# Will this change to a Trainium2 kernel pass its check?

The kernel runs 3 model parts in a row (tinyllama, hgrn, minicpm2) on the 8 cores of one Trainium2 chip. It is written with Tile and Bass and kept as a source tree under src/, which a build step joins into one file. The check builds it, runs it in the instruction-level simulator with the race detector on, and compares the outputs with a reference. The source before the change passes.

## The change

~~~diff
--- a/src/minicpm2/ffn.py
+++ b/src/minicpm2/ffn.py
@@ -16,7 +16,7 @@
     return [
         Load(w_down, strips(w_down[:, 0 : HID_TILES - 1, :], rows(src[0:full, :]), 3) + strips(w_down[SKIP:P, HID_TILES - 1, :], src[full:HID, :], 3)),
     ]
-def run(kit):
+def run(kit, meanwhile):
     nc = kit.nc
     gate, up = kit.kept.pop("m_w_gu")
     x1 = kit.kept["m_x1"]
@@ -40,6 +40,7 @@
     nc.scalar.activation(act[:], both[:, 0], ACT.Silu)
     nc.vector.tensor_mul(hid[:], act[:], both[:, 1])
     down(kit, kit.kept.pop("m_w_down"), hid)
+    meanwhile()
 def down(kit, w_down, hid):
     nc = kit.nc
     last, got = kit.take("m_last"), kit.boxes.next(0, B, KT)
--- a/src/schedule.py
+++ b/src/schedule.py
@@ -38,8 +38,7 @@
         with tc.manual_schedule(engines={PE, POOL}):
             first_loads(kit)
             first_layer(kit)
-            second_layer(kit)
-            third_layer(kit)
+            third_layer(kit, second_layer(kit))
 def first_loads(kit):
     push = kit.stream.push
     push(t_embed.loads(kit))
@@ -97,25 +96,20 @@
     t_ffn.close(kit, 1)
     h_enter.send(kit, 1)
     h_enter.send_sums(kit, 1)
-    h_oproj.run(kit, 0)
     push(m_ffn.loads(kit) + m_qkv.loads(kit) + m_oproj.loads(kit), after=project(kit, 1))
-    behind = h_ffn.gate_up(kit, 0)
-    behind.held = True
-    up = behind.steps()
-    steps.run(up[:2])
-    h_oproj.run(kit, 1)
-    behind.held = False
-    behind.send()
-    steps.run(up[2:])
-    ahead = h_ffn.gate_up(kit, 1)
-    up = ahead.steps()
+    for c in range(COUNT):
+        h_oproj.run(kit, c)
+    behind, ahead = (h_ffn.gate_up(kit, c) for c in range(COUNT))
+    steps.run(behind.steps()[:2])
     m_setup.blanks(kit)
-    steps.run(up)
-    with kit.tc.issue_after(ahead.made.ins):
+    steps.run(ahead.steps())
+    steps.run(behind.steps()[2:])
+    with kit.tc.issue_after(behind.made.ins):
         m_qkv.double(kit)
-    for c in range(COUNT):
-        steps.run(h_ffn.down(kit, c).steps())
+    rest = h_ffn.down(kit, 0).steps()
+    steps.run(h_ffn.down(kit, 1).steps())
     m_qkv.enter(kit)
+    return rest
 def project(kit, c):
     groups = h_project.steps(kit, c)
     first = groups[0]()
@@ -123,16 +117,15 @@
     steps.run(groups[1:])
     h_oproj.send(kit, c, after=kept)
     return first
-def third_layer(kit):
+def third_layer(kit, rest):
     done = Outputs(kit)
-    toks = [done.turn(c, kit.kept["h_y"][c]) for c in range(COUNT)]
     outputs.store_kept(kit, 0, kit.outs[0])
     kit.stream.push(m_cache.value_loads(kit) + m_ffn.down_loads(kit), after=m_qkv.run(kit))
     m_attention.scores(kit)
     m_attention.mix(kit)
-    mark = m_oproj.run(kit, meanwhile=lambda: outputs.store_kept(kit, 1, kit.outs[0]))
+    mark = m_oproj.run(kit, meanwhile=lambda: steps.run(rest))
     for c in range(COUNT):
-        done.store(c, toks[c], kit.outs[1], after=mark)
-    m_ffn.run(kit)
+        done.store(c, done.turn(c, kit.kept["h_y"][c]), kit.outs[1], after=mark)
+    m_ffn.run(kit, meanwhile=lambda: outputs.store_kept(kit, 1, kit.outs[0]))
     m_close.run(kit)
 
~~~

## Review

The change moves the second-layer down steps for index 0 of range(COUNT) into the third layer and reorders gate_up steps. What does src/schedule.py contain before the change, in its first eighty lines, for the layer order and the kit?

~~~text
$ cat -n src/schedule.py | sed -n '1,80p'
1	from src.common import boxes, consts, outputs, steps, workspace
2	from src.common.arena import Arena
3	from src.common.banks import Banks
4	from src.common.chunks import COUNT
5	from src.common.evac import Evac
6	from src.common.exchange import Line
7	from src.common.kit import Kit
8	from src.common.outputs import Outputs
9	from src.common.stream import Stream
10	from src.common.types import PE, POOL
11	from src.hgrn import enter as h_enter
12	from src.hgrn import ffn as h_ffn
13	from src.hgrn import oproj as h_oproj
14	from src.hgrn import plan as h_plan
15	from src.hgrn import project as h_project
16	from src.hgrn import vectors as h_vectors
17	from src.minicpm2 import attention as m_attention
18	from src.minicpm2 import cache as m_cache
19	from src.minicpm2 import close as m_close
20	from src.minicpm2 import ffn as m_ffn
21	from src.minicpm2 import oproj as m_oproj
22	from src.minicpm2 import plan as m_plan
23	from src.minicpm2 import qkv as m_qkv
24	from src.minicpm2 import setup as m_setup
25	from src.tinyllama import attention as t_attention
26	from src.tinyllama import embed as t_embed
27	from src.tinyllama import ffn as t_ffn
28	from src.tinyllama import oproj as t_oproj
29	from src.tinyllama import plan as t_plan
30	from src.tinyllama import qkv as t_qkv
31	from src.tinyllama import vectors as t_vectors
32	def run(tc, ins, outs):
33	    plan = [*consts.PLAN, *workspace.PLAN, *boxes.PLAN, *outputs.PLAN, *t_plan.PLAN, *h_plan.PLAN, *m_plan.PLAN]
34	    with tc.sbuf_pool(name="arena", bufs=1) as sbuf, tc.psum_pool(name="banks", bufs=1) as psum:
35	        arena = Arena(sbuf, plan)
36	        mail = boxes.Boxes(arena)
37	        kit = Kit(tc, tc.nc, ins, outs, arena, Banks(psum), Stream(tc), mail, Line(tc, mail.all()))
38	        with tc.manual_schedule(engines={PE, POOL}):
39	            first_loads(kit)
40	            first_layer(kit)
41	            second_layer(kit)
42	            third_layer(kit)
43	def first_loads(kit):
44	    push = kit.stream.push
45	    push(t_embed.loads(kit))
46	    kit.start()
47	    push(t_embed.small_loads(kit) + t_qkv.loads(kit))
48	    kit.find_core()
49	    push(t_oproj.loads(kit))
50	def vectors(kit):
51	    t_vectors.add(kit)
52	    h_vectors.add(kit)
53	    m_setup.vectors(kit)
54	    return kit.vectors.loads()
55	def first_layer(kit):
56	    push = kit.stream.push
57	    t_qkv.double_key(kit)
58	    t_embed.run(kit)
59	    t_qkv.run(kit)
60	    loads = t_ffn.loads(kit)
61	    push(vectors(kit) + m_cache.key_loads(kit) + loads[:4])
62	    t_attention.start(kit)
63	    t_attention.scores(kit, 2)
64	    t_attention.scores(kit, 1)
65	    t_attention.mix(kit, 2)
66	    t_attention.scores(kit, 0)
67	    t_attention.mix(kit, 1)
68	    t_oproj.send(kit, 1)
69	    t_attention.mix(kit, 0)
70	    t_oproj.send(kit, 0)
71	    kit.vectors.finish()
72	    h_project.biases(kit)
73	    m_setup.matrices(kit)
74	    evac = Evac(kit.nc)
75	    m_cache.turn_keys(kit, evac, range(0, 6))
76	    for c in range(COUNT):
77	        t_oproj.run(kit, c)
78	    m_cache.turn_keys(kit, evac, range(6, 12))
79	    wave = t_ffn.gate_up(kit, 0).wave_steps(4)
80	    mark = wave[0]()
~~~

Lines 33 to 37 of src/schedule.py build the arena, the banks and the line before the manual schedule opens. What do gate_up and down of src/hgrn/ffn.py allocate?

~~~text
$ cat -n src/hgrn/ffn.py | sed -n '1,80p'
1	from src.common import glu, norms
2	from src.common.stream import Load
3	from src.common.types import CORES, P
4	from src.common.weights import Weights, rows, zipped
5	from src.hgrn.config import D, HID_TILES, KT, OWN, OWNERS
6	def loads(kit):
7	    kit.kept["h_w_gu"] = pair = [Weights(kit, f"h_w_{name}", KT, 1) for name in ("gate", "up")]
8	    return zipped(*[w.loads((0, rows(kit.ins[f"hgrn_w_m{name}"]))) for w, name in zip(pair, ("gate", "up"))])
9	def down_loads(kit):
10	    tile = kit.take("h_w_down.0")
11	    kit.kept["h_w_down"] = Weights(kit, "h_w_down", CORES * len(HID_TILES), 1, [tile])
12	    return [Load(tile, ((tile[:], rows(kit.ins["hgrn_w_mdown"][:, kit.own_clipped(OWN, D)])),))]
13	def gate_up(kit, c):
14	    gx_all, ss_all = kit.kept["h_feed"][c]
15	    rstd, hid = kit.take(f"h_rstd{c}"), kit.take(f"h_hid{c}")
16	    factors = norms.Factors(kit, ss_all[0:OWNERS], f"h_rstd_col{c}", rstd, D)
17	    feed = [(k, gx_all[:, k // 2, k % 2, :]) for k in range(KT)]
18	    return glu.GateUp(kit, feed, kit.kept["h_w_gu"], HID_TILES, factors, hid, box(kit, c))
19	def box(kit, c):
20	    return kit.boxes.hidden(c)
21	def down(kit, c):
22	    y = kit.take(f"h_y{c}")
23	    kit.kept.setdefault("h_y", []).append(y)
24	    return glu.Down(kit, box(kit, c), kit.kept["h_w_down"], HID_TILES, kit.kept["h_x1"][c][:], y[:])
~~~

Line 23 of src/hgrn/ffn.py appends h_y in call order, and down(0) is still built first; the box is kit.boxes.hidden(c). What does GateUp in src/common/glu.py take from the banks and send, and when, at construction or inside steps?

~~~text
$ cat -n src/common/glu.py | sed -n '1,80p'
1	from src.common import norms
2	from src.common.matmul import accumulate
3	from src.common.types import ACT, P
4	class GateUp:
5	    def __init__(self, kit, feed, weights, tiles, factors, hid, box=None):
6	        self.kit, self.feed, self.weights, self.tiles, self.factors, self.hid = kit, feed, weights, tiles, factors, hid
7	        self.box = box
8	        self.waiting, self.held = [], False
9	    def steps(self):
10	        return [lambda i=i: self.tile(i) for i in range(len(self.tiles))]
11	    def wave_steps(self, parts):
12	        return [*[lambda n=n: self.wave(n, parts) for n in range(parts)], self.settle]
13	    def wave(self, n, parts):
14	        nc, t = self.kit.nc, self.hid.shape[-1]
15	        if n == 0:
16	            self.banks = [self.kit.bank("acc", [P, 2, t]) for _ in self.tiles]
17	            self.factors.sums()
18	        lo, hi = len(self.feed) * n // parts, len(self.feed) * (n + 1) // parts
19	        done = []
20	        for ps, first in zip(self.banks, self.tiles):
21	            for at, (k, x) in enumerate(self.feed[lo:hi], lo):
22	                for half, w in enumerate(self.weights):
23	                    last = at == len(self.feed) - 1
24	                    done.append(nc.tensor.matmul(ps[:, half, :], w.at(k, first, P), x, start=at == half == 0, stop=last, skip_group_check=True))
25	        if n == 0:
26	            self.factors.spread()
27	        return done[0]
28	    def settle(self):
29	        late = None
30	        for i, ps in enumerate(self.banks):
31	            now = self.halves(i, ps)
32	            late and late()
33	            late = now
34	        late()
35	    def tile(self, i):
36	        nc, lo, t = self.kit.nc, self.tiles[i], self.hid.shape[-1]
37	        if i == 0:
38	            self.factors.sums()
39	        ps = self.kit.bank("acc", [P, 2, t])
40	        for half, w in enumerate(self.weights):
41	            done = accumulate(nc, ps[:, half, :], [(w.at(k, lo, P), x) for k, x in self.feed])
42	        if i == 0:
43	            self.factors.spread()
44	        self.halves(i, ps)()
45	        return done
46	    def send(self):
47	        while self.waiting:
48	            i = self.waiting.pop(0)
49	            self.kit.line.gather(self.box[:, :, i : i + 2, :], self.hid[:, i : i + 2, :])
50	    def halves(self, i, ps):
51	        nc, t = self.kit.nc, self.hid.shape[-1]
52	        both, act = self.kit.glu_work(t)
53	        nc.vector.tensor_mul(both[:], ps[:], self.factors.out[:].unsqueeze(1).to_broadcast([P, 2, t]))
54	        nc.scalar.activation(act[:], both[:, 0, :], ACT.Silu)
55	        def join():
56	            self.made = nc.vector.tensor_mul(self.hid[:, i, :], act[:], both[:, 1, :])
57	            if self.box is not None and i % 2:
58	                self.waiting.append(i - 1)
59	                self.held or self.send()
60	        return join
61	def parts(kit, name, hid, w_down, part):
62	    tiles = range(hid.shape[1])
63	    def group(s):
64	        cols = [(2 * s + j) * P for j in range(2)]
65	        return [(lambda bank, j=j: bank[:, j, :], [(w_down.at(i, col, P), hid[:, i, :]) for i in tiles]) for j, col in enumerate(cols)]
66	    groups = [(group(s), part[:, s]) for s in range(part.shape[1])]
67	    kit.pipeline.run(name, groups, [P, 2, hid.shape[-1]], [hid, *w_down.tiles], kit.boxes.hid)
68	def close(kit, got, x1, out):
69	    nc = kit.nc
70	    ps = kit.bank("tr", list(x1.shape))
71	    for r in range(got.shape[1]):
72	        nc.tensor.matmul(ps[:].rearrange("p j t -> p (j t)"), kit.consts.ident[:], got[:, r].rearrange("p j t -> p (j t)"), start=r == 0, stop=r == got.shape[1] - 1)
73	    return nc.vector.tensor_add(out, ps[:], x1)
74	class Down:
75	    def __init__(self, kit, box, w_down, tiles, x1, out):
76	        self.kit, self.box, self.w, self.tiles, self.x1, self.out = kit, box, w_down, tiles, x1, out
77	        self.arrived = {}
78	    def steps(self):
79	        pairs = range(0, len(self.tiles), 2)
80	        return [*[lambda i=i: self.pair(i) for i in pairs], self.leave]
~~~

With a box, GateUp queues each pair of tiles in the join that halves returns, lines 55 to 59 of src/common/glu.py, and send, lines 46 to 49, gathers the queued pairs, at once unless held is set; the change therefore alters the order of gathers and receipts. How do Down.pair and Down.leave wait for arrivals?

~~~text
$ cat -n src/common/glu.py | sed -n '80,120p'
80	        return [*[lambda i=i: self.pair(i) for i in pairs], self.leave]
81	    def pair(self, first):
82	        nc, t, last = self.kit.nc, self.out.shape[-1], len(self.tiles)
83	        if first == 0:
84	            self.ps = self.kit.bank("acc", [P, 2, t])
85	        for r in range(self.box.shape[1]):
86	            for i in range(first, min(first + 2, last)):
87	                for j in range(2):
88	                    begin, end = first == r == i == j == 0, r == self.box.shape[1] - 1 and i == last - 1
89	                    lhsT = self.w.at(r * last + i, j * P, P)
90	                    done = nc.tensor.matmul(self.ps[:, j, :], lhsT, self.box[:, r, i, :], start=begin, stop=end, skip_group_check=True)
91	                    self.arrived.setdefault(first // 2, done)
92	    def leave(self):
93	        self.kit.nc.vector.tensor_add(self.out, self.ps[:], self.x1)
~~~

Down.pair reads the box directly on the tensor engine, lines 85 to 91, with no explicit wait in this class, and leave reads the bank and x1. How does Line.gather in src/common/exchange.py order the sends and let the receiver wait for them?

~~~text
$ cat -n src/common/exchange.py | sed -n '1,80p'
1	from src.common.stream import SYNC
2	from src.common.types import CORES
3	CHIP = [list(range(CORES))]
4	MOVES = 48
5	SPREAD = "R p j t -> S p R j t"
6	DEAL = "R p S j t -> S p R j t"
7	ROWS = "R p d t -> S (R p) d t"
8	class Line:
9	    def __init__(self, tc, boxes):
10	        self.tc = tc
11	        with tc.collective(replica_groups=CHIP, shared_outs=boxes, sems=MOVES, stream="line") as self.cc:
12	            self.cc.wait_entry_barrier(synchronizes=boxes)
13	            self.free = list(self.cc.sems)
14	    def gather(self, dst, src, pattern=SPREAD, after=None):
15	        self._move(dst, src, after, repeat=pattern)
16	    def scatter(self, dst, src, pattern=DEAL):
17	        self._move(dst, src, None, rearrange=pattern)
18	    def _move(self, dst, src, after, **form):
19	        sem = self.free.pop(0)
20	        inc = self.cc.remote_dma_broadcast_einops(dst, src, remote_sem=sem, **form)
21	        if after is not None:
22	            self.tc.add_manual_dep(self.cc.last_trigger.ins, after.ins.name, SYNC, reason="leave the DMA engines to the others")
23	        self.cc.wait_inc(sem, inc, acquire=[dst])
~~~

Each move takes its own semaphore from the free list, lines 19 to 23 of src/common/exchange.py, so a count cannot be met by another move there. A remote write into a reused box region has no handshake in those lines. How does src/common/boxes.py place the boxes and reuse them?

~~~text
$ cat -n src/common/boxes.py | sed -n '1,80p'
1	from src.common.arena import Buf, each
2	from src.common.chunks import BLOCK, COUNT, STARTS, T, TOKENS, WIDTHS
3	from src.common.types import BF16, CORES, P
4	HID_TILES = 4
5	PLAN = [
6	    *[b for i in range(2) for b in each(f"box{i}", (P, CORES, 2, T), BF16, "start", "end")],
7	    *[b for i in range(2) for b in each(f"row_box{i}", (CORES, 2, T), BF16, "start", "end")],
8	    Buf("hid_box", (P, CORES * HID_TILES * TOKENS), BF16, "start", "end"),
9	]
10	class Boxes:
11	    def __init__(self, arena):
12	        self.wide = [[arena.take(f"box{i}{c}") for i in range(2)] for c in range(COUNT)]
13	        self.rows = [[arena.take(f"row_box{i}{c}") for i in range(2)] for c in range(COUNT)]
14	        self.hid = arena.take("hid_box")
15	        self.turn, self.row_turn = [0] * COUNT, [0] * COUNT
16	    def all(self):
17	        pairs = [box for kind in (self.wide, self.rows) for pair in kind for box in pair]
18	        return [box[:] for box in (*pairs, self.hid)]
19	    def next(self, c, width=None, parts=2):
20	        box = self.wide[c][self.turn[c] % 2]
21	        self.turn[c] += 1
22	        width = width or WIDTHS[c]
23	        flat = box[:].rearrange("p r j t -> p (r j t)")
24	        return flat[:, 0 : CORES * parts * width].rearrange("p (r j t) -> p r j t", r=CORES, j=parts)
25	    def next_row(self, c):
26	        box = self.rows[c][self.row_turn[c] % 2]
27	        self.row_turn[c] += 1
28	        return box[:]
29	    def outputs(self):
30	        n = CORES * 2 * P
31	        flat = [self.hid[0:BLOCK, i * n : (i + 1) * n] for i in range(self.hid.shape[1] // n)]
32	        return [x.rearrange("p (r f) -> p r f", r=CORES) for x in flat]
33	    def spare(self, c):
34	        n = CORES * 2
35	        return self.hid[:, n * STARTS[c] : n * (STARTS[c] + WIDTHS[c])].rearrange("p (r j t) -> p r j t", r=CORES, j=2)
36	    def hidden(self, c):
37	        n = CORES * HID_TILES
38	        return self.hid[:, n * STARTS[c] : n * (STARTS[c] + WIDTHS[c])].rearrange("p (r i t) -> p r i t", r=CORES, i=HID_TILES)
~~~

The hid box is shared: hidden(c), spare(c) and outputs() are views of the same hid_box bytes, lines 29 to 38 of src/common/boxes.py. Down for chunk 0 now reads hidden(0) much later. Which output regions do keep, store_kept and Outputs in src/common/outputs.py write, and when?

~~~text
$ cat -n src/common/outputs.py | sed -n '1,80p'
1	from src.common.arena import Buf, each
2	from src.common.chunks import BLOCK, BLOCKS, H, STARTS, T
3	from src.common.types import BF16, CORES, P
4	PLAN = [
5	    *each("y_tok", (BLOCK, H, 2 * P), BF16, "h_ffn1", "m_close"),
6	    *each("y_keep", (P, CORES, 2, T), BF16, "h_project", "m_ffn"),
7	    Buf("y_all", (BLOCK, max(BLOCKS), CORES * 2 * P), BF16, "h_close", "m_close"),
8	]
9	def keep(kit, c, y_all):
10	    tile = kit.kept[f"y_keep{c}"] = kit.take(f"y_keep{c}")
11	    return kit.nc.scalar.copy(tile[:], y_all)
12	def store_kept(kit, c, out):
13	    nc, y, tok = kit.nc, kit.kept.pop(f"y_keep{c}"), kit.arena.again("y_all")
14	    for i in range(BLOCKS[c]):
15	        for lo in range(0, CORES, 4):
16	            ps = kit.bank("tr", [BLOCK, 8, P], dtype=BF16)
17	            for r in range(lo, lo + 4):
18	                for j in range(2):
19	                    nc.tensor.transpose(ps[:, 2 * (r - lo) + j, :], y[:, r, j, i * BLOCK : (i + 1) * BLOCK], kit.consts.ident[:])
20	            nc.scalar.copy(tok[:, i, lo * 2 * P : (lo + 4) * 2 * P], ps[:].rearrange("p k f -> p (k f)"))
21	        row = STARTS[c] + i * BLOCK
22	        nc.sync.dma_start(out=out[row : row + BLOCK, :], in_=tok[:, i, :])
23	class Outputs:
24	    def __init__(self, kit):
25	        self.kit, self.places = kit, kit.boxes.outputs()
26	    def turn(self, c, y):
27	        nc = self.kit.nc
28	        tok = self.kit.take(f"y_tok{c}")
29	        ps = self.kit.bank("tr", [BLOCK, BLOCKS[c], 2, P], dtype=BF16)
30	        for i in range(BLOCKS[c]):
31	            for j in range(2):
32	                nc.tensor.transpose(ps[:, i, j, :], y[:, j, i * BLOCK : (i + 1) * BLOCK], self.kit.consts.ident[:])
33	        nc.scalar.copy(tok[:], ps[:].rearrange("p i j f -> p i (j f)"))
34	        return tok
35	    def store(self, c, tok, out, after=None):
36	        owners = out.shape[-1] // (2 * P)
37	        for i in range(BLOCKS[c]):
38	            got, lo = self.places.pop(0), STARTS[c] + i * BLOCK
39	            self.kit.line.gather(got, tok[:, i, :], "R p f -> S p R f", after)
40	            done = self.kit.nc.sync.dma_start(out=out[lo : lo + BLOCK, :].rearrange("p (r f) -> p r f", r=owners), in_=got[:, 0:owners, :])
41	        return done
~~~

Line 6 of src/common/outputs.py gives y_keep a life from h_project to m_ffn, y_tok starts at h_ffn1, and store uses places of hid_box through a gather at line 39. How does src/common/arena.py place buffers and treat the first and last stage of a life?

~~~text
$ cat -n src/common/arena.py | sed -n '1,80p'
1	from dataclasses import dataclass
2	from concourse import mybir
3	from src.common.chunks import BLOCK, COUNT, H, fill
4	from src.common.epochs import INDEX
5	ALIGN = 64
6	LIMIT = 212_736
7	SMALL = 1024
8	SEED = 7
9	@dataclass(frozen=True)
10	class Buf:
11	    name: str
12	    shape: tuple
13	    dtype: object
14	    born: str
15	    dies: str
16	    @property
17	    def bytes(self):
18	        n = mybir.dt.size(self.dtype)
19	        for extent in self.shape[1:]:
20	            n *= extent
21	        return -(-n // ALIGN) * ALIGN
22	    def meets(self, other):
23	        return INDEX[self.born] <= INDEX[other.dies] and INDEX[other.born] <= INDEX[self.dies]
24	def each(name, shape, dtype, born, dies):
25	    return [Buf(f"{name}{c}", fill(shape, c), dtype, born, dies) for c in range(COUNT)]
26	def split_col(name, born, dies):
27	    out = each(name, (BLOCK, H), mybir.dt.float32, born, dies)
28	    return out + [Buf(f"{name}{c}_split", fill((BLOCK, 2, H), c), mybir.dt.bfloat16, born, dies) for c in range(COUNT)]
29	def fit(order):
30	    at, top, placed = {}, 0, []
31	    for b in order:
32	        spot = 0
33	        for lo, hi in sorted((at[p.name], at[p.name] + p.bytes) for p in placed if p.meets(b)):
34	            if spot + b.bytes <= lo:
35	                break
36	            spot = max(spot, hi)
37	        at[b.name] = spot
38	        top = max(top, spot + b.bytes)
39	        placed.append(b)
40	    return at, top
41	def pack(bufs, rounds=600):
42	    order = sorted(bufs, key=lambda b: (b.bytes < SMALL, INDEX[b.born] - INDEX[b.dies], -b.bytes))
43	    large = sum(b.bytes >= SMALL for b in bufs)
44	    at, top = fit(order)
45	    seed = SEED
46	    for _ in range(rounds):
47	        if top <= LIMIT:
48	            break
49	        seed = (seed * 1103515245 + 12345) % 2**31
50	        i, j = seed // 7 % large, seed // 7919 % large
51	        trial = list(order)
52	        trial.insert(j, trial.pop(i))
53	        found = fit(trial)
54	        if found[1] <= top:
55	            order, (at, top) = trial, found
56	    assert top <= LIMIT, f"the plan needs {top} bytes a partition"
57	    return at
58	class Arena:
59	    def __init__(self, pool, bufs):
60	        self.pool, self.bufs, self.at = pool, {b.name: b for b in bufs}, pack(bufs)
61	        assert len(self.bufs) == len(bufs), "two buffers of one name"
62	    def take(self, name):
63	        b = self.bufs.pop(name)
64	        return self.pool.tile(list(b.shape), b.dtype, name=name, offset=self.at[name])
65	    def again(self, name):
66	        b = self.bufs[name]
67	        return self.pool.tile(list(b.shape), b.dtype, name=name, offset=self.at[name])
68	    def take_chunks(self, name, count):
69	        return [self.take(f"{name}{i}") for i in range(count)]
~~~

Lives are inclusive at both ends by line 23 of src/common/arena.py, and two buffers whose lives do not meet may share bytes. What lives do h_y, h_x1, h_w_down, h_rstd and h_hid have in src/hgrn/plan.py?

~~~text
$ cat -n src/hgrn/plan.py | sed -n '1,80p'
1	from src.common import weights
2	from src.common.arena import Buf, each, split_col
3	from src.common.chunks import T, WIDEST
4	from src.common.types import BF16, CORES, F32, P
5	from src.hgrn.config import CH, CT, D, HID, HID_TILES, KT, OWN, PAD
6	SCRATCH = ("pre", "keep", "lose")
7	PLAN = [
8	    *weights.bufs("h_w_yuf", KT, 3 * CH + PAD, 1, "t_attend", "h_mix"),
9	    Buf("h_w_o", (CT, 2 * CORES, OWN), BF16, "t_attend", "h_ffn"),
10	    *weights.bufs("h_w_gate", KT, HID, 1, "t_attend", "h_ffn1"),
11	    *weights.bufs("h_w_up", KT, HID, 1, "t_attend", "h_ffn1"),
12	    *weights.bufs("h_w_down", CORES * len(HID_TILES), OWN, 1, "t_wave3", "h_close"),
13	    Buf("h_half_bias", (CT, 2), F32, "start", "h_mix"),
14	    *each("h_sq0", (P, 2, T), BF16, "t_wave0", "h_mix"),
15	    *each("h_ss0", (1, 2, T), BF16, "t_wave0", "h_mix"),
16	    *split_col("h_rstd0_col", "h_project", "h_mix"),
17	    *each("h_rstd0", (P, T), F32, "h_project", "h_mix"),
18	    *[Buf(f"h_{name}{m}", (CT, 3 if name == "pre" else 1, WIDEST), F32, "h_project", "h_mix") for m in range(2) for name in SCRATCH],
19	    *[b for m in range(2) for b in each(f"h_trail{m}_", (CT, 1, T), F32, "h_project", "h_mix")],
20	    *each("h_mixT", (CT, 2, T), BF16, "h_project", "h_mix"),
21	    *each("h_x1", (P, 2, T), F32, "h_mix", "h_close"),
22	    *each("h_sq", (P, 2, T), BF16, "h_mix", "h_ffn"),
23	    *each("h_gx", (P, 2, T), BF16, "h_mix", "h_ffn1"),
24	    *each("h_ss", (1, 2, T), BF16, "h_mix", "h_ffn1"),
25	    *split_col("h_rstd_col", "h_ffn", "h_ffn1"),
26	    *each("h_rstd", (P, T), F32, "h_ffn", "h_ffn1"),
27	    *each("h_hid", (P, len(HID_TILES), T), BF16, "h_ffn", "h_close"),
28	    *each("h_y", (P, 2, T), BF16, "h_ffn", "m_close"),
29	]
~~~

The lives of h_w_down and h_x1 end at h_close by lines 12 and 21 of src/hgrn/plan.py. What epoch list does src/common/epochs.py hold?

~~~text
$ grep -rnE . src/common/epochs.py
1:ORDER = (
2:    "start",
3:    "t_qkv",
4:    "t_attend",
5:    "t_mix",
6:    "t_ffn",
7:    "t_wave0",
8:    "t_wave1",
9:    "t_wave2",
10:    "t_wave3",
11:    "h_project",
12:    "h_mix",
13:    "h_ffn",
14:    "h_ffn1",
15:    "h_close",
16:    "m_qkv",
17:    "m_attend",
18:    "m_mix",
19:    "m_ffn",
20:    "m_close",
21:    "end",
22:)
23:INDEX = {name: i for i, name in enumerate(ORDER)}
~~~

src/common/epochs.py puts m_qkv, m_attend and m_mix right after h_close, so buffers born in those epochs do not meet h_w_down and may lie on it, which weighs most now. Which sizes and widths does src/common/chunks.py set?

~~~text
$ cat -n src/common/chunks.py | sed -n '1,40p'
1	TOKENS = 384
2	WIDTHS = (256, 128)
3	STARTS = (0, 256)
4	COUNT = len(WIDTHS)
5	WIDEST = max(WIDTHS)
6	BLOCK = 128
7	BLOCKS = tuple(w // BLOCK for w in WIDTHS)
8	T, H = "t", "h"
9	def fill(shape, c):
10	    return tuple({T: WIDTHS[c], H: BLOCKS[c]}.get(n, n) for n in shape)
11	def overlap(lo, hi):
12	    for c, start in enumerate(STARTS):
13	        a, b = max(lo, start), min(hi, start + WIDTHS[c])
14	        if a < b:
15	            yield c, a - start, b - start, a - lo
~~~

Chunk 0 is 256 tokens wide and chunk 1 is 128, starts 0 and 256, by lines 2 and 3 of src/common/chunks.py. Outputs.store gathers into hid_box views that also hold hidden(0). Where in src/minicpm2/oproj.py is meanwhile called against the send and the receipt, and what is mark?

~~~text
$ cat -n src/minicpm2/oproj.py | sed -n '1,60p'
1	from src.common.matmul import accumulate
2	from src.common.stream import whole
3	from src.common.types import ALU, CORES, P
4	from src.minicpm2.config import B, DEPTH, E, G, KT
5	def loads(kit):
6	    kit.kept["m_w_o"] = w = kit.take("m_w_o")
7	    return [whole(w, kit.ins["minicpm2_w_o"].rearrange("(g e) n -> e g n", e=E), 3)]
8	def run(kit, meanwhile):
9	    nc = kit.nc
10	    w, mix, part, got = kit.kept.pop("m_w_o"), kit.take("m_mix"), kit.take("m_part"), kit.boxes.next(0, B, KT)
11	    one = kit.bank("acc", [E, B * G])
12	    nc.tensor.matmul(one[:], kit.kept["m_mats"][1][:], kit.kept["m_halves"][:], start=True, stop=True)
13	    nc.vector.tensor_copy(mix[:].rearrange("e b g -> e (b g)"), one[:])
14	    ps = kit.bank("acc", [P, KT, B])
15	    for m in range(KT):
16	        accumulate(nc, ps[:, m, :], [(w[:, g, m * P : (m + 1) * P], mix[:, :, g]) for g in range(G)])
17	    nc.scalar.copy(part[:], ps[:])
18	    kit.line.gather(got, part[:])
19	    meanwhile()
20	    kit.kept["m_x1"] = x1 = kit.take("m_x1")
21	    return add_parts(kit, got, kit.kept["m_x"], x1[:])
22	def add_parts(kit, got, x, out):
23	    nc = kit.nc
24	    ps = kit.bank("acc", [P, KT, B])
25	    mark = accumulate(nc, ps[:].rearrange("p k b -> p (k b)"), [(kit.consts.ident[:], got[:, r].rearrange("p k b -> p (k b)")) for r in range(CORES)])
26	    nc.vector.scalar_tensor_tensor(out, ps[:], DEPTH, x, ALU.mult, ALU.add)
27	    return mark
~~~

In src/minicpm2/oproj.py the gather of part at line 18 precedes meanwhile at line 19, so the deferred reads of hidden(0) follow the send that the other cores wait for. Arena offsets remain open.

## Verdict

1. The change runs h_ffn.down(0) through meanwhile in m_oproj.run, behind the gather of part (src/minicpm2/oproj.py 18-19), instead of before m_qkv.enter.
2. Down.pair reads hidden(0) of hid_box (glu.py 85-91). boxes.py 29-38 with widths 256 and 128 puts hidden(0) at elements 0 to 8192 (8*4*256). Outputs.store gathers into places of 8*2*128 = 2048 elements each; two blocks for chunk 0 and one for chunk 1 fill 0 to 6144.
3. Before, each core's down(0) preceded its part send in tensor order, and mark on another core waited for that part, so store followed all those reads. Now part leaves before them. A faster core can reach mark, turn and store while another core still reads hidden(0). Line._move (exchange.py 18-23) adds no handshake for the store's gather.
4. Each move has its own semaphore (exchange.py 19), closing count mixing.
5. Open: h_w_down and h_x1 die at h_close (hgrn/plan.py 12, 21) but are read in m_mix. Buffers born in m_qkv, m_attend and m_mix may lie on them; offsets were not computed, so deadlock stays possible.
6. The unordered remote write weighs most: likely data race.

Forecast: data race.

## The check

~~~text
tile_stack_tinyllama_hgrn_minicpm2.py: 47 modules, 1571 lines
E   concourse.bass_interp.WorkerRaceCondition: Worker process crashed during simulation: 1 (exit code 1), 2 (exit code 1), 4 (exit code 1), 6 (exit code 1), 7 (exit code 1), 8 (exit code 1)
E   Worker 1 raised bass_rust.RaceCondition: Multi-core race on hid_box_108: prior op issued by core 0, current op issued by core 1 (detected on core 0)
E   WRITE(hid_box_108) without proper synchronization with prior op READ(hid_box_108) which is core 0 PE instruction #3316, but this WRITE is only synchronized with core 0 PE instructions through #3308.
E   Prior Instruction I-2890 :  PE Matmult out=[dt.float32@acc141_2886_set+256:[[512, 128], [1, 256]]] in=[dt.bfloat16@hid_box_108_set+256:[[12288, 128], [1, 256]], dt.bfloat16@h_w_down.0_1666_set+384:[[8192, 128], [1, 128]]] start_tensor_calc=False stop_tensor_calc=False tile_size=(128, 128) tile_position=(0, 0) ldweights=False  layer=timed_kernel
E   Current Instruction I-2970 :  PL RemoteDMABroadcastHostgenTriggerAnt wait:S[Activation_88]>=94 out=[dt.bfloat16@hid_box_108_set:[[12288, 128], [1, 2048]]] in=[dt.bfloat16@y_tok0_2963_set:[[512, 128], [1, 256]]] contiguous_bytes=512 remote_sem=149 remote_sem_name=collective_24_88 local_sem_update=SyncUpdate(sync_type='semaphore', id=182, ant_name='DMAHOSTGEN1_88', update_mode='sem-add-imm', update_value=16, update_reg=None) src_stride_d=0 src_stride_i=262144 src_stride_j=0 dst_stride_s=512 dst_stride_i=262144 dst_stride_j=0 dim_i=128 dim_j=1 dst_shared=False cce=0 cce_dtype=0 replica_group_size=8 port_peer_only=False  layer=timed_kernel
E   Prior READ AP: PhysicalAccessPattern(ap=[[12288, 128], [1, 256]], offset=256, dtype=dt.bfloat16, dynamic_ap_info=None, memref='hid_box_108', memsetref='hid_box_108_set', shape_register=None, bass_ap=None)
E   Current WRITE AP: PhysicalAccessPattern(ap=[[12288, 128], [1, 256]], offset=256, dtype=dt.bfloat16, dynamic_ap_info=None, memref='hid_box_108', memsetref='hid_box_108_set', shape_register=None, bass_ap=None)
E   Shadow view of prior READ:2148
E   Shadow view of current WRITE:2148
E   Prior Instruction Traceback:
E     File "test_sim_stack_tinyllama_hgrn_minicpm2.py", line 1161, in test_tile_stack_tinyllama_hgrn_minicpm2
E       _rtest()
E     File "test_sim_stack_tinyllama_hgrn_minicpm2.py", line 867, in test_tile_stack_tinyllama_hgrn_minicpm2
E       _ret = tile_stack_tinyllama_hgrn_minicpm2_kernel(tc, ins, outs)
E     File "src/main.py:8, in tile_stack_tinyllama_hgrn_minicpm2_kernel
E       schedule__run(tc, ins, outs)
E     File "src/schedule.py:41, in schedule__run
E       schedule__third_layer(kit, schedule__second_layer(kit))
E     File "src/schedule.py:126, in schedule__third_layer
E       mark = minicpm2_oproj__run(kit, meanwhile=lambda: common_steps__run(rest))
E     File "src/minicpm2/oproj.py:19, in minicpm2_oproj__run
E       meanwhile()
E     File "src/schedule.py:126, in <lambda>
E       mark = minicpm2_oproj__run(kit, meanwhile=lambda: common_steps__run(rest))
E     File "src/common/steps.py:3, in common_steps__run
E       step()
E     File "src/common/glu.py:80, in <lambda>
E       return [*[lambda i=i: self.pair(i) for i in pairs], self.leave]
E     File "src/common/glu.py:90, in pair
E       done = nc.tensor.matmul(self.ps[:, j, :], lhsT, self.box[:, r, i, :], start=begin, stop=end, skip_group_check=True)
E   Current Instruction Traceback:
E     File "test_sim_stack_tinyllama_hgrn_minicpm2.py", line 1161, in test_tile_stack_tinyllama_hgrn_minicpm2
E       _rtest()
E     File "test_sim_stack_tinyllama_hgrn_minicpm2.py", line 867, in test_tile_stack_tinyllama_hgrn_minicpm2
E       _ret = tile_stack_tinyllama_hgrn_minicpm2_kernel(tc, ins, outs)
E     File "src/main.py:8, in tile_stack_tinyllama_hgrn_minicpm2_kernel
E       schedule__run(tc, ins, outs)
E     File "src/schedule.py:41, in schedule__run
E       schedule__third_layer(kit, schedule__second_layer(kit))
E     File "src/schedule.py:128, in schedule__third_layer
...
E       trigger = self.tc.nc.gpsimd.remote_dma_broadcast_einops(
E     File "concourse/bass.py", line 830, in remote_dma_broadcast_einops
E   (The other workers' errors are in this exception's `raised`, and on stderr.)
1 failed
~~~

## Finding the cause

The message confirms the race: core 1's store gather writes hid_box elements that core 0's down(0) matmul reads, and is synchronized only through PE instruction 3308, before 3316. A later receipt or other bytes may cure it. Which exchanges and boxes does src/minicpm2/ffn.py use?

~~~text
$ cat -n src/minicpm2/ffn.py | sed -n '1,70p'
1	from src.common import norms
2	from src.common.matmul import accumulate
3	from src.common.stream import Load, strips
4	from src.common.types import ACT, P
5	from src.common.weights import Weights, rows
6	from src.minicpm2.config import B, D, HID, HID_TILES, KT
7	STARTS = [*range(0, (HID_TILES - 1) * P, P), HID - P]
8	SKIP = (HID_TILES - 1) * P - STARTS[-1]
9	def loads(kit):
10	    kit.kept["m_w_gu"] = pair = [Weights(kit, f"m_w_{name}", KT, 1) for name in ("gate", "up")]
11	    return [load for w, name in zip(pair, ("gate", "up")) for load in w.loads((0, rows(kit.ins[f"minicpm2_w_{name}"])))]
12	def down_loads(kit):
13	    w_down = kit.kept["m_w_down"] = kit.take("m_w_down")
14	    kit.nc.gpsimd.memset(w_down[0:SKIP, HID_TILES - 1, :], 0.0)
15	    src, full = kit.ins["minicpm2_w_down"], (HID_TILES - 1) * P
16	    return [
17	        Load(w_down, strips(w_down[:, 0 : HID_TILES - 1, :], rows(src[0:full, :]), 3) + strips(w_down[SKIP:P, HID_TILES - 1, :], src[full:HID, :], 3)),
18	    ]
19	def run(kit, meanwhile):
20	    nc = kit.nc
21	    gate, up = kit.kept.pop("m_w_gu")
22	    x1 = kit.kept["m_x1"]
23	    gx, sq, col, rstd = kit.take("m_gx"), kit.take("m_sq2"), kit.take("m_rstd2"), kit.take("m_rstd_t")
24	    nc.vector.tensor_mul(gx[:], x1[:], kit.vectors.cols_of("m_g_m", KT).unsqueeze(2).to_broadcast([P, KT, B]))
25	    nc.scalar.activation(sq[:], x1[:], ACT.Square)
26	    sums = kit.bank("acc", [B, 1])
27	    accumulate(nc, sums[:], [(sq[:, k, :], kit.consts.ones_col[:]) for k in range(KT)])
28	    norms.finish(kit, col[:], sums[:], 1.0 / D)
29	    halves = kit.take("m_rstd2_split")
30	    norms.split(kit, col[:], halves)
31	    both, act, hid = kit.take("m_both"), kit.take("m_act"), kit.take("m_hid")
32	    pair = [kit.bank("acc", [P, HID_TILES, B]) for _ in range(2)]
33	    for ps, w in zip(pair, (gate, up)):
34	        for i, lo in enumerate(STARTS):
35	            accumulate(nc, ps[:, i, :], [(w.at(k, lo, P), gx[:, k, :]) for k in range(KT)])
36	        if w is gate:
37	            norms.spread(kit, halves, rstd[:])
38	    for half, ps in enumerate(pair):
39	        nc.vector.tensor_mul(both[:, half], ps[:], rstd[:].unsqueeze(1).to_broadcast([P, HID_TILES, B]))
40	    nc.scalar.activation(act[:], both[:, 0], ACT.Silu)
41	    nc.vector.tensor_mul(hid[:], act[:], both[:, 1])
42	    down(kit, kit.kept.pop("m_w_down"), hid)
43	    meanwhile()
44	def down(kit, w_down, hid):
45	    nc = kit.nc
46	    last, got = kit.take("m_last"), kit.boxes.next(0, B, KT)
47	    ps = kit.bank("acc", [P, KT, B])
48	    for m in range(KT):
49	        accumulate(nc, ps[:, m, :], [(w_down[:, i, m * P : (m + 1) * P], hid[:, i, :]) for i in range(HID_TILES)])
50	    nc.scalar.copy(last[:], ps[:])
51	    kit.line.gather(got, last[:])
52	    kit.kept["m_last_all"] = got
~~~

src/minicpm2/ffn.py takes a chunk 0 box and sends its partial sums only after the products, at lines 46 to 51. Output places apart from hidden(0) may be possible. Which lines of src take boxes.next or next_row, for which chunk?

~~~text
$ grep -rnE 'boxes\.(next|next_row|wide|rows|turn)\b|m_last_all|\.places|kept\["m_x"\]' src
src/minicpm2/close.py:7:    add_parts(kit, kit.kept.pop("m_last_all"), kit.kept.pop("m_x1")[:], y[:])
src/minicpm2/ffn.py:46:    last, got = kit.take("m_last"), kit.boxes.next(0, B, KT)
src/minicpm2/ffn.py:52:    kit.kept["m_last_all"] = got
src/minicpm2/qkv.py:23:    x = kit.boxes.next(COUNT - 1, B)
src/minicpm2/qkv.py:27:    kit.kept["m_x"] = x[:, 0:OWNERS].rearrange("p r j t -> p (r j) t")
src/minicpm2/qkv.py:30:    x, w = kit.kept["m_x"], kit.kept.pop("m_w_qkv")
src/minicpm2/oproj.py:10:    w, mix, part, got = kit.kept.pop("m_w_o"), kit.take("m_mix"), kit.take("m_part"), kit.boxes.next(0, B, KT)
src/minicpm2/oproj.py:21:    return add_parts(kit, got, kit.kept["m_x"], x1[:])
src/common/outputs.py:25:        self.kit, self.places = kit, kit.boxes.outputs()
src/common/outputs.py:38:            got, lo = self.places.pop(0), STARTS[c] + i * BLOCK
src/tinyllama/ffn.py:24:    part, got = kit.boxes.spare(c), kit.boxes.next(c)
src/tinyllama/oproj.py:15:    got = kit.boxes.next(c)
src/tinyllama/oproj.py:33:    gx_all, ss_all = kit.boxes.next(c), kit.boxes.next_row(c)
src/hgrn/enter.py:12:    y_all = kit.boxes.next(c)
src/hgrn/enter.py:18:    ss_all = kit.boxes.next_row(c)
src/hgrn/oproj.py:13:    got = kit.boxes.next(c)[0:CT]
src/hgrn/oproj.py:28:    gx_all, ss_all = kit.boxes.next(c), kit.boxes.next_row(c)
~~~

The grep showed that no chunk 1 box is taken after Outputs is built: takers for COUNT - 1 end at qkv.py 23, and m_ffn and m_oproj take chunk 0. Does storing through hidden(1) and a chunk 1 box remove the race?

The race detector names core 1's store gather of y_tok0 writing hid_box from element 256, while core 0's PE instruction 3316, a down(0) matmul of glu.py line 90, reads element 256; the write is ordered only through PE instruction 3308. The new lambda steps.run(rest) set it off. Places 0 to 2 end at 6144, inside hidden(0), which ends at 8192. Places 4 and 5 lie in hidden(1), 8192 to 12288, read by down(1) ahead of the part send. The third block fits the next chunk 1 box (8*2*128 = 2048 elements), which holds gx_all of chunk 1, read by gate_up before that send.

~~~diff
--- a/src/common/outputs.py
+++ b/src/common/outputs.py
@@ -1,5 +1,5 @@
 from src.common.arena import Buf, each
-from src.common.chunks import BLOCK, BLOCKS, H, STARTS, T
+from src.common.chunks import BLOCK, BLOCKS, COUNT, H, STARTS, T
 from src.common.types import BF16, CORES, P
 PLAN = [
     *each("y_tok", (BLOCK, H, 2 * P), BF16, "h_ffn1", "m_close"),
@@ -22,7 +22,8 @@
         nc.sync.dma_start(out=out[row : row + BLOCK, :], in_=tok[:, i, :])
 class Outputs:
     def __init__(self, kit):
-        self.kit, self.places = kit, kit.boxes.outputs()
+        last = kit.boxes.next(COUNT - 1).rearrange("p r j t -> p r (j t)")
+        self.kit, self.places = kit, [*kit.boxes.outputs()[2 * BLOCKS[0] :], last]
     def turn(self, c, y):
         nc = self.kit.nc
         tok = self.kit.take(f"y_tok{c}")
~~~

The check likely passes: the three output blocks land only on bytes whose readers precede the part send on every core, so mark orders them, and down(0) stays deferred. The offsets of h_w_down and h_x1 were not computed.

~~~text
tile_stack_tinyllama_hgrn_minicpm2.py: 47 modules, 1572 lines
Relative error of output 0 in the simulator: 4.787e-03
Relative error of output 1 in the simulator: 6.377e-03
Relative error of output 2 in the simulator: 6.126e-03
1 passed
~~~

The fix was run again with one part left out at a time (lines of the changed kernel):
- src/common/outputs.py:2: needed; without it: E   NameError: name 'COUNT' is not defined
- src/common/outputs.py:25: needed; without it: E   concourse.bass_interp.WorkerRaceCondition: Worker process crashed during simulation: 1 (exit code 1), 2 (exit code 1), 3 (exit code 1), 4 (exit code 1), 5 (exit code 1), 6 (exit code 1), 8 (exit c

## Why

In the changed src/schedule.py, steps.run(rest) runs down(0) as meanwhile in src/minicpm2/oproj.py, line 19, after the gather of part at line 18. The mark is the accumulation over all cores' parts in add_parts, so it no longer shows that other cores' down(0) reads of hidden(0) are over. Outputs.store then gathers y_tok0 into those bytes: the RaceCondition names core 1's write against core 0's PE instruction 3316, synchronized only through 3308. With the output blocks in hidden(1) and a chunk 1 box the check passed; with src/common/outputs.py:25 left out, WorkerRaceCondition returned. The runs do not isolate the blocks from one another. To carry away: the output gathers held where the receiving core's tensor-engine reads of those bytes preceded its part send, and raced where down(0) read them after it.

Read before the verdict: src/schedule.py:1-80, src/hgrn/ffn.py:1-80, src/common/glu.py:1-80, src/common/glu.py:80-120, src/common/exchange.py:1-80, src/common/boxes.py:1-80, src/common/outputs.py:1-80, src/common/arena.py:1-80, src/hgrn/plan.py:1-80, src/common/chunks.py:1-40, src/minicpm2/oproj.py:1-60.
